# Will this change to a Trainium2 kernel pass its check?

The kernel runs 3 model parts in a row (gptneo, difft, gpt2xl) on the 8 cores of one Trainium2 chip. It is written with Tile and Bass and kept as a source tree under src/, which a build step joins into one file. The check builds it, runs it in the instruction-level simulator with the race detector on, and compares the outputs with a reference. The source before the change passes.

## The change

~~~diff
--- a/src/common/arena.py
+++ b/src/common/arena.py
@@ -22,18 +22,23 @@
         bisect.insort(placed, (at, at + size, born, dies))
         out[name] = at
     return out, max((p[1] for p in placed), default=0)
-def pack(rows, limit=0, tries=400):
-    rng = random.Random(1)
-    names = sorted(rows, key=lambda n: (-(rows[n][2] - rows[n][1] + 1) * rows[n][0], n))
-    best = place(rows, names)
-    for _ in range(tries):
-        if best[1] <= limit:
-            break
-        got = place(rows, names)
-        best = got if got[1] < best[1] else best
-        top = max(names, key=lambda n: got[0][n] + rows[n][0])
-        at = names.index(top)
-        names.insert(rng.randrange(at) if at else 0, names.pop(at))
+def pack(rows, limit=0, seeds=8, tries=1500):
+    best = None
+    for seed in range(1, seeds + 1):
+        rng = random.Random(seed)
+        names = sorted(rows, key=lambda n: ((rows[n][1] - rows[n][2]) * rng.uniform(0.7, 1.3), n))
+        now = place(rows, names)
+        for i in range(tries):
+            best = now if best is None or now[1] < best[1] else best
+            if best[1] <= limit:
+                return best
+            name = rng.choice([n for n in names if now[0][n] + rows[n][0] >= now[1] - BANK])
+            at = names.index(name)
+            trial = names[:at] + names[at + 1 :]
+            trial.insert(rng.randrange(at + 1), name)
+            then = place(rows, trial)
+            if then[1] <= now[1] + 3000 * (1 - i / tries) * rng.random():
+                names, now = trial, then
     return best
 def spans(order):
     first, last = {"start": -1, "end": len(order)}, {"start": -1, "end": len(order)}
--- a/src/common/ctx.py
+++ b/src/common/ctx.py
@@ -1,5 +1,4 @@
 from src.common.world import ACT, ALU
-LAST = {}
 class Ctx:
     def __init__(self, tc, ins, outs, arena):
         self.tc, self.nc, self.ins, self.outs, self.arena = tc, tc.nc, ins, outs, arena
@@ -22,5 +21,5 @@
         return nc.vector.tensor_scalar(out=out, in0=in_, scalar1=scale, scalar2=bias, op0=ALU.mult, op1=ALU.add)
 def chain(nc, out, pairs, first=True, last=True):
     for i, (lhsT, rhs) in enumerate(pairs):
-        LAST["pe"] = nc.tensor.matmul(out, lhsT=lhsT, rhs=rhs, start=first and i == 0, stop=last and i == len(pairs) - 1)
+        nc.tensor.matmul(out, lhsT=lhsT, rhs=rhs, start=first and i == 0, stop=last and i == len(pairs) - 1)
 
--- a/src/common/rows.py
+++ b/src/common/rows.py
@@ -17,5 +17,5 @@
     whole = nc.dram_tensor(f"{chunk.name}_whole", [chunk.tokens, width], BF16)
     rows_to_root(k, whole[:, :], rows, stream, chunk.blocks)
     yield
-    nc.sync.dma_start(out=out[chunk.span, :], in_=whole[:, :])
+    nc.sync.dma_start(out=out[chunk.span, :], in_=whole[:, :], max_dma_last_dim=2048)
 
--- a/src/common/stream.py
+++ b/src/common/stream.py
@@ -1,7 +1,6 @@
-from concourse import mybir
-from src.common.ctx import LAST
 RING = 16
-DESCRIPTOR = 1024
+DEPTH = 3
+ROW = 1024
 class Weight:
     def __init__(self, tiles, each):
         self.tiles, self.each = tiles, each
@@ -12,47 +11,66 @@
     each = -(-kt // pieces)
     return {f"{name}.{i}": ([p, min(each, kt - i * each), c], dtype, f"+{name}", dies) for i in range(pieces)}
 class Ring:
-    def __init__(self, tc, name, count=RING):
-        self.tc, self.sems, self.turn = tc, [tc.alloc_semaphore(f"{name}{i}") for i in range(count)], 0
-    def send(self, tiles, transfers, cap=DESCRIPTOR, after=None):
-        sem = self.sems[self.turn % len(self.sems)]
-        self.turn += 1
-        with self.tc.tile_critical(done={(sem, 16 * len(transfers)): tiles}) as section:
-            for engine, out, src in transfers:
-                engine.dma_start(out=out, in_=src, max_dma_last_dim=cap).then_inc(sem, 16)
-        if after is not None:
-            wait = mybir.DependencyInfo(mybir.DependencyClass.Sync, mybir.DependencyReason.DATA)
-            self.tc.add_manual_dep(section, after.ins.name, wait, reason="a load that starts no earlier, to leave the DMA engines to the exchanges")
+    def __init__(self, tc):
+        self.tc, self.turn, self.slot = tc, 0, 0
+        self.fast = [tc.alloc_semaphore(f"fast{i}") for i in range(RING)]
+        self.paced = [tc.alloc_semaphore(f"paced{i}") for i in range(DEPTH)]
+    def send(self, tiles, transfers, fast=False):
+        sems, first = self.paced, self.slot
+        if fast:
+            sems, first = [self.fast[self.turn % RING]], 0
+            self.turn += 1
+        else:
+            self.slot += len(transfers)
+        done = {}
+        with self.tc.tile_critical(done=done):
+            count = dict.fromkeys(range(len(sems)), 0)
+            for i, (engine, out, src) in enumerate(transfers):
+                s = (first + i) % len(sems)
+                if count[s] and not fast:
+                    engine.wait_ge(sems[s], count[s])
+                engine.dma_start(out=out, in_=src).then_inc(sems[s], 16)
+                count[s] += 16
+            done |= {(sems[s], n): tiles for s, n in count.items() if n}
 class Stream:
     def __init__(self, k):
-        self.k, self.lists, self.ring, self.weights = k, {}, Ring(k.tc, "load"), {}
-    def add(self, name, *sources, turned=False, cap=DESCRIPTOR):
-        self.lists[name] = sources, turned, cap
+        self.k, self.lists, self.ring, self.weights = k, {}, Ring(k.tc), {}
+    def add(self, name, *sources, turned=False):
+        self.lists[name] = sources, turned
     def issue(self, name):
         nc, a = self.k.nc, self.k.arena
         tiles, at, each = [], 0, None
-        sources, turned, cap = self.lists.pop(name)
+        sources, turned = self.lists.pop(name)
         while f"{name}.{len(tiles)}" in a.table:
             piece = f"{name}.{len(tiles)}"
             tile, (p, kt, _) = a.new(piece), a.table[piece][0]
             each = each or kt
             transfers, col = [], 0
             for src in sources:
-                cols = slice(col, col + src.shape[1])
-                col = cols.stop
+                wide = src.shape[1]
                 if turned:
-                    transfers.append((nc.sync, tile[:, :, cols], src.rearrange("(p k) c -> p k c", p=p)[:, at : at + kt, :]))
-                    continue
-                full = min(kt, src.shape[0] // p - at)
-                step = full if src.shape[1] * 2 <= DESCRIPTOR else 1
-                for i in range(0, full, step or 1):
-                    rows = src[(at + i) * p : (at + i + step) * p, :]
-                    transfers.append((nc.sync, tile[:, i : i + step, cols], rows.rearrange("(k p) c -> p k c", p=p)))
-                if full < kt:
-                    rest = src.shape[0] - (at + full) * p
-                    transfers.append((nc.sync, tile[:rest, full, cols], src[(at + full) * p :, :]))
-            self.ring.send([tile], transfers, cap, LAST.get("pe"))
+                    transfers.append((nc.sync, tile[:, :, col : col + wide], src.rearrange("(p k) c -> p k c", p=p)[:, at : at + kt, :]))
+                else:
+                    transfers += [(nc.sync, *t) for t in cut(tile, src, p, kt, at, col)]
+                col += wide
+            self.ring.send([tile], transfers, turned)
             tiles.append(tile)
             at += kt
         self.weights[name] = Weight(tiles, each)
+def cut(tile, src, p, kt, at, col):
+    wide, left = src.shape[1], src.shape[0] - at * p
+    most = ROW // 2
+    step = max(1, most // wide)
+    full = min(kt, left // p)
+    for i in range(0, full, step):
+        n = min(step, full - i)
+        rows = src[(at + i) * p : (at + i + n) * p, :].rearrange("(k p) c -> p k c", p=p)
+        for c in range(0, wide, most):
+            end = min(c + most, wide)
+            yield tile[:, i : i + n, col + c : col + end], rows[:, :, c:end]
+    if full < kt:
+        rest = left - full * p
+        for c in range(0, wide, most):
+            end = min(c + most, wide)
+            yield tile[:rest, full, col + c : col + end], src[(at + full) * p :, c:end]
 
--- a/src/difft/config.py
+++ b/src/difft/config.py
@@ -4,6 +4,6 @@
 HIDDEN, MT = 512, 4
 EPS, SCALE, HEAD_GAIN, CUT = 1e-05, 0.102062073, 0.4, 0.6
 CHUNKS = {"A": Chunk("dA", 0, 1), "B": Chunk("dB", 1, 2), "C": Chunk("dC", 3, 1)}
-PIECES = {"A": 1, "B": 2, "C": 1}
+PIECES = {"A": 1, "B": 1, "C": 1}
 WIDEST = max(c.tokens for c in CHUNKS.values())
 
--- a/src/gpt2xl/cache.py
+++ b/src/gpt2xl/cache.py
@@ -1,18 +1,22 @@
-from src.common.ctx import LAST
 from src.common.world import BF16
 from src.gpt2xl.config import DH, HEADS, PAIRS, SEQS
 from src.gpt2xl.plan import P
 HALF = SEQS // 2
+HEADS_EACH = 8
+def slices(k, t, src, at):
+    for h in range(0, src.shape[1], HEADS_EACH):
+        end = min(h + HEADS_EACH, src.shape[1])
+        yield k.nc.sync, t[:, at + h : at + end, :], src[:, h:end, :]
 def load_keys(k, ring, half):
     src = k.ins[P + "k_past"][half * HALF : (half + 1) * HALF].rearrange("b h s e -> s (b h) e")
     t = k.arena.new("x_k")
-    ring.send([t], [(k.nc.sync, t[:], src)], after=LAST.get("pe"))
+    ring.send([t], list(slices(k, t, src, 0)))
 def load_values(k, ring):
     t, transfers = k.arena.new("x_v"), []
     for b in range(0, SEQS, HALF):
         src = k.ins[P + "v_past"][b : b + HALF].rearrange("b h s e -> s (b h) e")
-        transfers.append((k.nc.sync, t[:, b * HEADS : (b + HALF) * HEADS, :], src))
-    ring.send([t], transfers, after=LAST.get("pe"))
+        transfers += slices(k, t, src, b * HEADS)
+    ring.send([t], transfers)
 def heads_of(j, b):
     at = b * HEADS + 2 * j
     return slice(at, at + (2 if j < PAIRS - 1 else 1))
--- a/src/gptneo/config.py
+++ b/src/gptneo/config.py
@@ -7,5 +7,6 @@
 CHUNKS = {"A": A, "B": B}
 PARTS = {"A": A.part("gA", 0, 2), "B": B.part("gB", 2, 2), "C": B.part("gC", 4, 1)}
 PIECES = 2
+NORM_PIECES = 1
 WHOLE = {"A": "gA", "B": "gB", "C": "gB"}
 
--- a/src/gptneo/mlp.py
+++ b/src/gptneo/mlp.py
@@ -2,21 +2,18 @@
 from src.common.ctx import chain
 from src.common.spread import gathered
 from src.common.world import ACT, F32
-from src.gptneo.config import KT, MT, PARTS, PIECES, WHOLE
-AHEAD = 2
+from src.gptneo.config import KT, MT, NORM_PIECES, PARTS, PIECES, WHOLE
 def up(k, chunk):
     nc, a, n = k.nc, k.arena, chunk.name
     hid, w, b = a.new(f"{n}_hid"), k.w["g_wup"], k.vec["gptneo_b_up"]
-    x = gathered(k, n, KT, PIECES)
-    for m0 in range(0, MT, AHEAD):
-        ms = range(m0, m0 + AHEAD)
-        outs = [a.bank("mm", [128, 8, chunk.own], F32) for _ in ms]
+    x = gathered(k, n, KT, NORM_PIECES)
+    for m in range(MT):
+        out = a.bank("mm", [128, 8, chunk.own], F32)
         for lo, hi in ((0, KT // 2), (KT // 2, KT)):
-            for m, out in zip(ms, outs):
-                chain(nc, out, [(w(kt)[:, m * 128 : (m + 1) * 128], x(kt)) for kt in range(lo, hi)], lo == 0, hi == KT)
-                if hi == KT:
-                    nc.scalar.activation(out=hid[:, m, :, :], in_=out, func=ACT.Gelu_apprx_tanh, bias=b[:, m : m + 1], scale=1.0)
-                yield
+            chain(nc, out, [(w(kt)[:, m * 128 : (m + 1) * 128], x(kt)) for kt in range(lo, hi)], lo == 0, hi == KT)
+            if hi == KT:
+                nc.scalar.activation(out=hid[:, m, :, :], in_=out, func=ACT.Gelu_apprx_tanh, bias=b[:, m : m + 1], scale=1.0)
+            yield
 def down(k, part):
     a = k.arena
     chunk, own = PARTS[part]
--- a/src/gptneo/norm.py
+++ b/src/gptneo/norm.py
@@ -5,10 +5,10 @@
 def load(k, ring, blocks):
     for j in blocks:
         t = k.arena.new(f"g_x{j}")
-        ring.send([t], [(k.nc.sync, t[:], k.ins["gptneo_x"][j * 128 : (j + 1) * 128, :])], cap=4096)
+        ring.send([t], [(k.nc.sync, t[:], k.ins["gptneo_x"][j * 128 : (j + 1) * 128, :])], fast=True)
 def load_gains(k, ring):
     t = k.arena.new("g_gb")
-    ring.send([t], [(k.nc.sync, t[:, i, :], k.ins[f"gptneo_{n}"][:].rearrange("(p k) -> p k", p=128)) for i, n in enumerate(("g_a", "b_a"))])
+    ring.send([t], [(k.nc.sync, t[:, i, :], k.ins[f"gptneo_{n}"][:].rearrange("(p k) -> p k", p=128)) for i, n in enumerate(("g_a", "b_a"))], fast=True)
     k.nc.scalar.copy(out=k.arena.new("g_gbf")[:], in_=t[:])
 def load_own(k):
     nc, x, t = k.nc, k.ins["gptneo_x"], k.arena.new("g_xown")
--- a/src/gptneo/plan.py
+++ b/src/gptneo/plan.py
@@ -1,6 +1,6 @@
 from src.common import partial, spread, stream as st
 from src.common.world import BF16, F32, cut
-from src.gptneo.config import CHUNKS, DH, HEADS, HIDDEN, KT, MT, PARTS, PIECES, WIDTH
+from src.gptneo.config import CHUNKS, DH, HEADS, HIDDEN, KT, MT, NORM_PIECES, PARTS, PIECES, WIDTH
 P = "gptneo_"
 SPEC = {P + n: cut(2, 1) for n in ("w_q", "w_k", "w_v", "w_up")} | {P + n: cut(2, 0) for n in ("w_o", "w_down")} | {P + "b_up": cut(1, 0)}
 VECTORS = ("b_o", "g_m", "b_m", "b_down", "b_up")
@@ -36,7 +36,7 @@
         f"{n}_hid": ([128, MT, 8, c.own], BF16, f"{n}.up", "gA.down" if s == "A" else ("gB.down", "gC.down")),
     }
     TILES |= partial.rows(f"{n}1", c, KT, PIECES, f"{n}.wo", f"{n}.mid")
-    TILES |= spread.rows(n, c, KT, PIECES, f"{n}.mid", f"{n}.up")
+    TILES |= spread.rows(n, c, KT, NORM_PIECES, f"{n}.mid", f"{n}.up")
 for s, (c, _) in PARTS.items():
     n = c.name
     TILES |= {
@@ -46,7 +46,7 @@
     TILES |= partial.rows(f"{n}2", c, KT, PIECES, f"{n}.down", f"{n}.fin")
 def loads(stream, ins):
     for n in ("w_q", "w_k", "w_v"):
-        stream.add("g_" + n.replace("_", ""), ins[P + n], turned=True, cap=4096)
+        stream.add("g_" + n.replace("_", ""), ins[P + n], turned=True)
     for n in ("w_o", "w_up", "w_down"):
         stream.add("g_" + n.replace("_", ""), ins[P + n])
 
--- a/src/gptneo/proj.py
+++ b/src/gptneo/proj.py
@@ -2,7 +2,7 @@
 from src.common.colnorm import ColNorm
 from src.common.spread import Spread
 from src.common.world import ALU
-from src.gptneo.config import EPS, HEADS, KT, PIECES
+from src.gptneo.config import EPS, HEADS, KT, NORM_PIECES, PIECES
 def run(k, chunk):
     a, n = k.arena, chunk.name
     mixT = a.get(f"{n}_mixT")
@@ -13,6 +13,6 @@
     res, x1 = a.get(f"{n}_res"), a.new(f"{n}_x1")
     norm = ColNorm(k, x1[:], a.get("g_mean"), EPS, k.vec["gptneo_g_m"], k.vec["gptneo_b_m"])
     yield from total.add_parts(k, f"{n}1", KT, PIECES, res, x1, norm.add)
-    norm.finish(Spread(k, n, chunk, KT, PIECES))
+    norm.finish(Spread(k, n, chunk, KT, NORM_PIECES))
     nc.vector.tensor_tensor(out=res[:], in0=x1[:], in1=k.vec["gptneo_b_down"].unsqueeze(1).to_broadcast(list(res.shape)), op=ALU.add)
 
--- a/src/order.py
+++ b/src/order.py
@@ -6,32 +6,30 @@
 vec.turn gA.attn*2 gB.norm*5 gA.attn*1 gB.norm*5 gA.attn gB.norm
 g.own
 gA.wo
++g_wdown
 gB.qkv*2 gB.attn*1 gB.qkv*1 gA.mid*2 gB.attn*1 gB.qkv*1 gA.mid gB.qkv
-+g_wdown
 gB.attn*2 gA.up*2 gB.attn*1 gA.up*2 gB.attn*1 gA.up*2 gB.attn*1 gA.up*2 gB.attn
++d_wqkv +d_wo +x_k
 gB.wo d.const
-gA.up*4
-+d_wqkv +d_wo
-gA.up*2 gB.mid*1 gA.up gB.mid*1 gA.down*1 gB.mid gA.down*4
-+x_k
-gA.down
+gA.up*6 gB.mid*1 gA.up gB.mid*1 gA.down*1 gB.mid gA.down
 gB.up*4 gA.fin*2 gB.up*2 gA.fin*1 gB.up*2 x.cache*2 gB.up*2 x.cache*2 gB.up*2 dA.qkv*1 gB.up*2 dA.qkv gB.up
 +d_wgu
-dA.attn*1 gB.down*1 gA.fin*1 dA.attn*1 gB.down*1 gA.fin*1 dA.attn*1 gB.down*1 x.cache*2 dA.attn gB.down*1 dA.wo gB.down
+dA.attn*1 gB.down*1 x.cache*2 dA.attn*1 gB.down*1 gA.fin*1 x.cache*1 dA.attn*1 gB.down*1 gA.fin*1 dA.attn gB.down*1 dA.wo gB.down
 gA.fin
+gC.down*1
 +d_wdown
-gC.down*1 dA.mid*1 gC.down*1 dA.mid gC.down
-gB.fin*2 x.cache*2 gB.fin*1
+dA.mid*1 gC.down*1 dA.mid gC.down
+gB.fin*2 x.cache*2 gB.fin*1 x.cache*1
 dA.up*2 gC.fin*2 dA.up gC.fin*1 dA.down
++x_wqkv
 x.cache gB.fin*1
 dB.qkv*2 dA.fin*1 dB.attn*1 dB.qkv dA.fin*1 dB.attn*1 dC.qkv*1 dA.fin*1 gB.fin*1 dB.attn*1 dC.qkv
-+x_wqkv +x_wo x.bias
++x_wo x.bias +x_v
 gC.fin*1 dC.attn*1 dB.attn*1 gB.fin gC.fin*1 x.qkv*1 dC.attn*1 dB.attn dA.fin dC.attn*1
 dB.wo x.qkv dC.attn gC.fin
-+x_v
++x_wup
 dC.wo
-+x_wup
-x.attn*2 dB.mid*2 x.attn*2 dB.mid x.attn*1 dC.mid*1 x.attn*1
+x.attn*2 dB.mid*1 x.attn*1 dB.mid x.attn*2 dC.mid*1 x.attn*1
 +x_wdown
 dC.mid x.attn
 dB.up*2 x.wo dB.up
@@ -39,7 +37,7 @@
 dB.down
 dC.down
 x.up
-dB.fin*2
+dB.fin*1
 x.down
 dB.fin*2
 dC.fin*3
~~~

## Review

Its largest part is src/common/stream.py, where Ring gains shared paced semaphores with waits inside a critical section. What does the file hold before the change?

~~~text
$ cat -n src/common/stream.py | sed -n '1,60p'
1	from concourse import mybir
2	from src.common.ctx import LAST
3	RING = 16
4	DESCRIPTOR = 1024
5	class Weight:
6	    def __init__(self, tiles, each):
7	        self.tiles, self.each = tiles, each
8	    def __call__(self, kt):
9	        return self.tiles[kt // self.each][:, kt % self.each, :]
10	def rows(name, shape, dtype, dies, pieces=1):
11	    p, kt, c = shape
12	    each = -(-kt // pieces)
13	    return {f"{name}.{i}": ([p, min(each, kt - i * each), c], dtype, f"+{name}", dies) for i in range(pieces)}
14	class Ring:
15	    def __init__(self, tc, name, count=RING):
16	        self.tc, self.sems, self.turn = tc, [tc.alloc_semaphore(f"{name}{i}") for i in range(count)], 0
17	    def send(self, tiles, transfers, cap=DESCRIPTOR, after=None):
18	        sem = self.sems[self.turn % len(self.sems)]
19	        self.turn += 1
20	        with self.tc.tile_critical(done={(sem, 16 * len(transfers)): tiles}) as section:
21	            for engine, out, src in transfers:
22	                engine.dma_start(out=out, in_=src, max_dma_last_dim=cap).then_inc(sem, 16)
23	        if after is not None:
24	            wait = mybir.DependencyInfo(mybir.DependencyClass.Sync, mybir.DependencyReason.DATA)
25	            self.tc.add_manual_dep(section, after.ins.name, wait, reason="a load that starts no earlier, to leave the DMA engines to the exchanges")
26	class Stream:
27	    def __init__(self, k):
28	        self.k, self.lists, self.ring, self.weights = k, {}, Ring(k.tc, "load"), {}
29	    def add(self, name, *sources, turned=False, cap=DESCRIPTOR):
30	        self.lists[name] = sources, turned, cap
31	    def issue(self, name):
32	        nc, a = self.k.nc, self.k.arena
33	        tiles, at, each = [], 0, None
34	        sources, turned, cap = self.lists.pop(name)
35	        while f"{name}.{len(tiles)}" in a.table:
36	            piece = f"{name}.{len(tiles)}"
37	            tile, (p, kt, _) = a.new(piece), a.table[piece][0]
38	            each = each or kt
39	            transfers, col = [], 0
40	            for src in sources:
41	                cols = slice(col, col + src.shape[1])
42	                col = cols.stop
43	                if turned:
44	                    transfers.append((nc.sync, tile[:, :, cols], src.rearrange("(p k) c -> p k c", p=p)[:, at : at + kt, :]))
45	                    continue
46	                full = min(kt, src.shape[0] // p - at)
47	                step = full if src.shape[1] * 2 <= DESCRIPTOR else 1
48	                for i in range(0, full, step or 1):
49	                    rows = src[(at + i) * p : (at + i + step) * p, :]
50	                    transfers.append((nc.sync, tile[:, i : i + step, cols], rows.rearrange("(k p) c -> p k c", p=p)))
51	                if full < kt:
52	                    rest = src.shape[0] - (at + full) * p
53	                    transfers.append((nc.sync, tile[:rest, full, cols], src[(at + full) * p :, :]))
54	            self.ring.send([tile], transfers, cap, LAST.get("pe"))
55	            tiles.append(tile)
56	            at += kt
57	        self.weights[name] = Weight(tiles, each)
~~~

The file shows one semaphore per section and an ordering on the last matmul; the lines did not show other users. Where in src/ are LAST, Ring, send, cap=, DESCRIPTOR, AHEAD, tile_critical, semaphores, PIECES, BANK, or pack( used, so that a stale name or another waiter shows?

~~~text
$ grep -rnE 'LAST|Ring|ring|\.send\(|cap=|DESCRIPTOR|AHEAD|tile_critical|semaphore|wait_ge|then_inc|\bPIECES\b|BANK|pack\(|add_manual_dep' src
src/stages.py:68:        return x_cache.transpose_keys(k, stream.ring)
src/stages.py:83:        return g_norm.load(k, stream.ring, range(2))
src/stages.py:85:        return g_norm.load(k, stream.ring, range(2, 5))
src/stages.py:87:        return g_norm.load_gains(k, stream.ring)
src/stages.py:91:        return x_cache.load_keys(k, stream.ring, 0)
src/stages.py:93:        return x_cache.load_values(k, stream.ring)
src/gptneo/proj.py:5:from src.gptneo.config import EPS, HEADS, KT, PIECES
src/gptneo/proj.py:10:    yield from partial.run(k, chunk, k.w["g_wo"], acts, KT, f"{n}1", PIECES, "av")
src/gptneo/proj.py:15:    yield from total.add_parts(k, f"{n}1", KT, PIECES, res, x1, norm.add)
src/gptneo/proj.py:16:    norm.finish(Spread(k, n, chunk, KT, PIECES))
src/gptneo/norm.py:5:def load(k, ring, blocks):
src/gptneo/norm.py:8:        ring.send([t], [(k.nc.sync, t[:], k.ins["gptneo_x"][j * 128 : (j + 1) * 128, :])], cap=4096)
src/gptneo/norm.py:9:def load_gains(k, ring):
src/gptneo/norm.py:11:    ring.send([t], [(k.nc.sync, t[:, i, :], k.ins[f"gptneo_{n}"][:].rearrange("(p k) -> p k", p=128)) for i, n in enumerate(("g_a", "b_a"))])
src/gptneo/config.py:9:PIECES = 2
src/gptneo/mlp.py:5:from src.gptneo.config import KT, MT, PARTS, PIECES, WHOLE
src/gptneo/mlp.py:6:AHEAD = 2
src/gptneo/mlp.py:10:    x = gathered(k, n, KT, PIECES)
src/gptneo/mlp.py:11:    for m0 in range(0, MT, AHEAD):
src/gptneo/mlp.py:12:        ms = range(m0, m0 + AHEAD)
src/gptneo/mlp.py:24:    yield from partial.run(k, chunk, k.w["g_wdown"], [hid[:, m, :, own] for m in range(MT)], KT, f"{chunk.name}2", PIECES)
src/gptneo/plan.py:3:from src.gptneo.config import CHUNKS, DH, HEADS, HIDDEN, KT, MT, PARTS, PIECES, WIDTH
src/gptneo/plan.py:38:    TILES |= partial.rows(f"{n}1", c, KT, PIECES, f"{n}.wo", f"{n}.mid")
src/gptneo/plan.py:39:    TILES |= spread.rows(n, c, KT, PIECES, f"{n}.mid", f"{n}.up")
src/gptneo/plan.py:46:    TILES |= partial.rows(f"{n}2", c, KT, PIECES, f"{n}.down", f"{n}.fin")
src/gptneo/plan.py:49:        stream.add("g_" + n.replace("_", ""), ins[P + n], turned=True, cap=4096)
src/gptneo/finish.py:2:from src.gptneo.config import KT, PARTS, PIECES, WHOLE
src/gptneo/finish.py:9:    yield from total.add_parts(k, f"{n}2", KT, PIECES, a.get(f"{WHOLE[part]}_res")[:, own, :], y, entry.add)
src/schedule.py:15:BANKS = {"mm": (0, 3, 1), "at": (3, 3, 1), "tp": (6, 2, 1)}
src/schedule.py:29:    arena = Arena(tc, places, tables(), BANKS)
src/common/ctx.py:2:LAST = {}
src/common/ctx.py:25:        LAST["pe"] = nc.tensor.matmul(out, lhsT=lhsT, rhs=rhs, start=first and i == 0, stop=last and i == len(pairs) - 1)
src/common/arena.py:7:BANK = 2048
src/common/arena.py:25:def pack(rows, limit=0, tries=400):
src/common/arena.py:60:        self.offsets, self.high = pack(rows, CAPACITY)
src/common/arena.py:74:        flat = self.ps.tile([128, each * BANK // 4], F32, name=f"ps_{group}", tag=group, bufs=count, offset=first * BANK)
src/common/colnorm.py:57:            spread.send(piece, h)
src/common/stream.py:2:from src.common.ctx import LAST
src/common/stream.py:4:DESCRIPTOR = 1024
src/common/stream.py:14:class Ring:
(76 lines in all)
~~~

The cut-off list shows LAST set in src/common/ctx.py line 25 and the table BANKS in src/schedule.py line 15; it did not show all users. The change adds a function cut to src/common/stream.py while src/gptneo/plan.py takes cut from src/common/world.py. Does src/build.py keep such names apart?

~~~text
$ cat -n src/build.py | sed -n '1,80p'
1	"""Joins the modules under src/ into the graded kernel file: python src/build.py [output file].
2	
3	The modules import each other as usual, by full path: "from src.common.arena import place", "from src.common import arena".
4	The walk starts at src/main.py. In the joined file each module's top-level names get the module's path as a prefix, so two
5	modules may use the same name. Not supported: "import *", imports of src modules inside a function, look-ups of a
6	module's names by string (globals(), getattr on a module), assignments to another module's names.
7	"""
8	import ast
9	import json
10	import sys
11	from pathlib import Path
12	
13	SRC = Path(__file__).resolve().parent
14	NAME = (SRC / "NAME").read_text().strip()
15	FUNCS = (ast.FunctionDef, ast.AsyncFunctionDef, ast.Lambda)
16	COMPS = (ast.ListComp, ast.SetComp, ast.DictComp, ast.GeneratorExp)
17	
18	
19	def path_of(module):
20	    return SRC.parent / (module.replace(".", "/") + ".py")
21	
22	
23	def bound(nodes):
24	    """Names that these statements bind in their own scope."""
25	    out, todo = set(), list(nodes)
26	    while todo:
27	        n = todo.pop()
28	        if isinstance(n, (ast.FunctionDef, ast.AsyncFunctionDef, ast.ClassDef)):
29	            out.add(n.name)
30	        elif isinstance(n, (ast.Import, ast.ImportFrom)):
31	            out |= {(a.asname or a.name).split(".")[0] for a in n.names}
32	        elif isinstance(n, COMPS):
33	            todo += [x for x in ast.walk(n) if isinstance(x, ast.NamedExpr)]
34	        elif not isinstance(n, ast.Lambda):
35	            if isinstance(n, ast.Name) and not isinstance(n.ctx, ast.Load):
36	                out.add(n.id)
37	            if isinstance(n, (ast.ExceptHandler, ast.MatchAs, ast.MatchStar)) and n.name:
38	                out.add(n.name)
39	            todo += ast.iter_child_nodes(n)
40	    return out
41	
42	
43	class Module:
44	    def __init__(self, name):
45	        self.name, self.text = name, path_of(name).read_text()
46	        self.tree = ast.parse(self.text, str(path_of(name)))
47	        self.prefix = "" if name == "src.main" else name.removeprefix("src.").replace(".", "_") + "__"
48	        self.names, self.modules, self.drop, self.edits, self.strong, self.futures = {}, {}, [], [], set(), []
49	        for n in ast.walk(self.tree):
50	            ours = isinstance(n, ast.ImportFrom) and (n.level or (n.module or "").split(".")[0] == "src")
51	            ours = ours or isinstance(n, ast.Import) and any(a.name.split(".")[0] == "src" for a in n.names)
52	            if ours and (n not in self.tree.body or getattr(n, "level", 0)):
53	                sys.exit(f"{path_of(name)}:{n.lineno}: import src modules at the top of the file, by full path")
54	            if ours:
55	                self.drop.append(n)
56	                for a in n.names:
57	                    if isinstance(n, ast.Import):
58	                        if not a.asname:
59	                            sys.exit(f"{path_of(name)}:{n.lineno}: write 'import {a.name} as x'")
60	                        self.modules[a.asname] = a.name
61	                    elif path_of(f"{n.module}.{a.name}").exists():
62	                        self.modules[a.asname or a.name] = f"{n.module}.{a.name}"
63	                    else:
64	                        self.names[a.asname or a.name] = (n.module, a.name, n.lineno)
65	            elif isinstance(n, ast.ImportFrom) and n.module == "__future__":
66	                self.drop.append(n)
67	        self.own = bound(n for n in self.tree.body if n not in self.drop)
68	        self.imports = list(dict.fromkeys([m for m, _, _ in self.names.values()] + list(self.modules.values())))
69	
70	    def resolve(self, name, at):
71	        if name in self.own:
72	            return self.name, self.prefix + name
73	        if name not in self.names:
74	            sys.exit(f"{at}: {self.name} has no name {name}")
75	        module, there, line = self.names[name]
76	        return load(module).resolve(there, f"{path_of(self.name)}:{line}")
77	
78	    def edit(self, line, col, old, new):
79	        if new != old:
80	            self.edits.append((line, col, old, new))
~~~

Lines 4 and 5 of src/build.py answer this: two modules may use the same name. The memory hazard remains: src/common/arena.py packs tiles by lifetimes taken from the order. How do spans, births, deaths and Arena.new guard reuse of bytes between tiles?

~~~text
$ cat -n src/common/arena.py | sed -n '1,80p'
1	import bisect
2	import math
3	import random
4	from concourse import mybir
5	from src.common.world import F32
6	ALIGN = 32
7	BANK = 2048
8	CAPACITY = 212_800
9	def size_of(shape, dtype, bufs):
10	    per = math.prod(shape[1:]) * mybir.dt.size(dtype)
11	    return (per + ALIGN - 1) // ALIGN * ALIGN * bufs
12	def place(rows, names):
13	    placed, out = [], {}
14	    for name in names:
15	        size, born, dies = rows[name]
16	        at = 0
17	        for off, end, b, d in placed:
18	            if b <= dies and born <= d:
19	                if off - at >= size:
20	                    break
21	                at = max(at, end)
22	        bisect.insort(placed, (at, at + size, born, dies))
23	        out[name] = at
24	    return out, max((p[1] for p in placed), default=0)
25	def pack(rows, limit=0, tries=400):
26	    rng = random.Random(1)
27	    names = sorted(rows, key=lambda n: (-(rows[n][2] - rows[n][1] + 1) * rows[n][0], n))
28	    best = place(rows, names)
29	    for _ in range(tries):
30	        if best[1] <= limit:
31	            break
32	        got = place(rows, names)
33	        best = got if got[1] < best[1] else best
34	        top = max(names, key=lambda n: got[0][n] + rows[n][0])
35	        at = names.index(top)
36	        names.insert(rng.randrange(at) if at else 0, names.pop(at))
37	    return best
38	def spans(order):
39	    first, last = {"start": -1, "end": len(order)}, {"start": -1, "end": len(order)}
40	    for i, (stage, _) in enumerate(order):
41	        first.setdefault(stage, i)
42	        last[stage] = i
43	    return first, last
44	def rows_of(order, tables):
45	    first, last = spans(order)
46	    table, rows = {}, {}
47	    for part in tables:
48	        for name, (shape, dtype, born, dies, *rest) in part.items():
49	            assert name not in table, name
50	            bufs = rest[0] if rest else 1
51	            table[name] = (shape, dtype, bufs)
52	            end = max(last[d] for d in (dies if isinstance(dies, tuple) else (dies,)))
53	            rows[name] = (size_of(shape, dtype, bufs), first[born], end)
54	            assert first[born] <= end, name
55	    return table, rows
56	class Arena:
57	    def __init__(self, tc, order, tables, banks):
58	        self.tc, self.banks, self.last = tc, banks, {}
59	        self.table, rows = rows_of(order, tables)
60	        self.offsets, self.high = pack(rows, CAPACITY)
61	        assert self.high <= CAPACITY, f"arena: {self.high} bytes of {CAPACITY}"
62	    def open(self, stack):
63	        self.sb = stack.enter_context(self.tc.tile_pool(name="arena", bufs=1))
64	        self.ps = stack.enter_context(self.tc.psum_pool(name="banks", bufs=1))
65	    def new(self, name):
66	        shape, dtype, bufs = self.table[name]
67	        tile = self.sb.tile(list(shape), dtype, name=name, tag=name, bufs=bufs, offset=self.offsets[name])
68	        self.last[name] = tile
69	        return tile
70	    def get(self, name):
71	        return self.last[name] if name in self.last else self.new(name)
72	    def bank(self, group, shape, dtype):
73	        first, count, each = self.banks[group]
74	        flat = self.ps.tile([128, each * BANK // 4], F32, name=f"ps_{group}", tag=group, bufs=count, offset=first * BANK)
75	        if dtype != F32:
76	            flat = flat[:].bitcast(dtype)
77	        flat = flat[: shape[0], : math.prod(shape[1:])]
78	        if len(shape) == 2:
79	            return flat
80	        names = "abcd"[: len(shape) - 1]
~~~

src/build.py prefixes the top-level names of every module but src.main, so the two functions named cut stay apart; src/common/arena.py lets bytes be shared where lifetimes in the order are disjoint. Open hazards: reuse of paced semaphores between sections, the mutated done dictionary, tile waits, engine order. Where do the libraries define tile_critical and done?

~~~text
$ grep -rnE 'tile_critical|\bdone\b|critical_done|def wait_ge|max_dma_last_dim' lib/concourse
(library or docs, not printed)
~~~

The search pointed to lib/concourse/tile_rust.pyi line 849 for tile_critical with done as a dictionary of semaphore and count. When is that dictionary read, may one semaphore serve several sections, and what do the text there and the lines after it say of waits inside the body?

~~~text
$ cat -n lib/concourse/tile_rust.pyi | sed -n '840,915p'
(library or docs, not printed)
~~~

Lines 840 to 915 of lib/concourse/tile_rust.pyi give tile_critical its signature and no behaviour, so the time at which done is read stays open. Which pages under docs/ describe done, reuse of its semaphores by later sections, and waits placed inside a critical body?

~~~text
$ grep -rnE 'done=|tile_critical' docs
(library or docs, not printed)
~~~

The grep pointed to docs/trainium-docs/programming-models/02-tile.md lines 118 to 160: values in done count from a section's entry and sections may share a semaphore. Do those lines also make each body's waits relative, and what do they demand before a shared semaphore may be raised again?

~~~text
$ cat -n docs/trainium-docs/programming-models/02-tile.md | sed -n '116,178p'
(library or docs, not printed)
~~~

The page showed done read at closing and, for a semaphore listed there, the body's own wait_ge on a constant raised by the count at entry and an increment from the same core held back while an earlier section's total on it is still outstanding; the paced semaphores are listed. Open: memory fit, banks held across yields, step counts of x.cache, exchange pieces. How does src/gpt2xl/cache.py consume x_k and yield?

~~~text
$ cat -n src/gpt2xl/cache.py | sed -n '1,60p'
1	from src.common.ctx import LAST
2	from src.common.world import BF16
3	from src.gpt2xl.config import DH, HEADS, PAIRS, SEQS
4	from src.gpt2xl.plan import P
5	HALF = SEQS // 2
6	def load_keys(k, ring, half):
7	    src = k.ins[P + "k_past"][half * HALF : (half + 1) * HALF].rearrange("b h s e -> s (b h) e")
8	    t = k.arena.new("x_k")
9	    ring.send([t], [(k.nc.sync, t[:], src)], after=LAST.get("pe"))
10	def load_values(k, ring):
11	    t, transfers = k.arena.new("x_v"), []
12	    for b in range(0, SEQS, HALF):
13	        src = k.ins[P + "v_past"][b : b + HALF].rearrange("b h s e -> s (b h) e")
14	        transfers.append((k.nc.sync, t[:, b * HEADS : (b + HALF) * HEADS, :], src))
15	    ring.send([t], transfers, after=LAST.get("pe"))
16	def heads_of(j, b):
17	    at = b * HEADS + 2 * j
18	    return slice(at, at + (2 if j < PAIRS - 1 else 1))
19	def groups():
20	    for j in range(PAIRS):
21	        for b in range(SEQS):
22	            yield j * SEQS + b, heads_of(j, b)
23	def transpose_keys(k, ring):
24	    nc, a = k.nc, k.arena
25	    kT = a.new("x_kT")
26	    view = kT[:].rearrange("p (j b) s -> p j b s", b=SEQS)
27	    for half in range(2):
28	        raw = a.get("x_k")
29	        for j0 in range(0, PAIRS, 2):
30	            pairs = range(j0, min(j0 + 2, PAIRS))
31	            ps = a.bank("tp", [128, len(pairs), HALF, 128], BF16)
32	            for j in pairs:
33	                for b in range(HALF):
34	                    heads = heads_of(j, b)
35	                    wide = (heads.stop - heads.start) * DH
36	                    nc.tensor.transpose(ps[:wide, j - j0, b, :], raw[:, heads, :].rearrange("s h e -> s (h e)"), a.get("ident")[:])
37	            k.evac(view[:wide, j0 : pairs.stop, half * HALF : (half + 1) * HALF, :], ps[:wide], on="a")
38	            if half == 0 and pairs.stop == PAIRS:
39	                load_keys(k, ring, 1)
40	            yield
~~~

The lines showed x_k filled twice, the second load inside the step loop of x.cache after the first half, one step per at most two pairs, and each tp bank evacuated before the yield. Open: exhausted stages, fit of the arena, exchange pieces. How does src/schedule.py run the steps and build the arena?

~~~text
$ cat -n src/schedule.py | sed -n '1,70p'
1	from contextlib import ExitStack
2	from src import order, stages
3	from src.common import colnorm, consts, rownorm, rsqrt, vectors
4	from src.common.arena import Arena
5	from src.common.ctx import Ctx
6	from src.common.order import parse, play
7	from src.common.stream import Stream
8	from src.common.vectors import Vectors
9	from src.common.world import ENGINES
10	from src.difft import enter as d_enter
11	from src.difft import plan as d_plan
12	from src.gpt2xl import enter as x_enter
13	from src.gpt2xl import plan as x_plan
14	from src.gptneo import plan as g_plan
15	BANKS = {"mm": (0, 3, 1), "at": (3, 3, 1), "tp": (6, 2, 1)}
16	ORDERED = {ENGINES.PE, ENGINES.Activation, ENGINES.DVE, ENGINES.SP}
17	def tables():
18	    return [consts.TILES, rownorm.TILES, colnorm.TILES, rsqrt.TILES, vectors.TILES, g_plan.TILES, d_plan.TILES, x_plan.TILES]
19	def constants(k):
20	    ins = k.ins
21	    consts.build(k)
22	    k.vec = Vectors(k)
23	    named = lambda layer, names: {layer + n: ins[layer + n] for n in names}
24	    k.vec.load(0, named(g_plan.P, g_plan.VECTORS) | named(d_plan.P, d_plan.VECTORS))
25	    k.vec.load(1, named(x_plan.P, x_plan.VECTORS))
26	    consts.averager(k, "g_mean", 2048)
27	def run(tc, ins, outs):
28	    places = parse(order.TEXT)
29	    arena = Arena(tc, places, tables(), BANKS)
30	    k = Ctx(tc, ins, outs, arena)
31	    with ExitStack() as stack:
32	        arena.open(stack)
33	        stream = Stream(k)
34	        k.w = stream.weights
35	        for loads in (g_plan.loads, d_plan.loads, x_plan.loads):
36	            loads(stream, ins)
37	        stack.enter_context(tc.manual_schedule(engines=ORDERED))
38	        with tc.nc.named_scope("start"):
39	            constants(k)
40	        play(k, places, stages.make(k, stream))
~~~

The run traces PE, Activation, DVE and SP in order, with mm at banks 0 to 2, at 3 to 5 and tp 6 to 7; exhausted steps lie in src/common/order.py, which those lines did not show. Open: NORM_PIECES of 1. How does src/common/spread.py size, send and count its pieces?

~~~text
$ cat -n src/common/spread.py | sed -n '1,70p'
1	from src.common.exchange import all_gather
2	from src.common.world import BF16
3	def rows(name, chunk, tiles, pieces, made, used):
4	    per = tiles // pieces
5	    out = {}
6	    for i in range(pieces):
7	        out[f"{name}_h{i}"] = ([128, per, chunk.own], BF16, made, used)
8	        out[f"{name}_all{i}"] = ([128, 8, per, chunk.own], BF16, made, used)
9	    return out
10	class Spread:
11	    def __init__(self, k, name, chunk, tiles, pieces):
12	        self.k, self.name, self.chunk, self.pieces, self.per = k, name, chunk, pieces, tiles // pieces
13	    def tiles(self, piece):
14	        return slice(piece * self.per, (piece + 1) * self.per)
15	    def new(self, piece):
16	        return self.k.arena.new(f"{self.name}_h{piece}")[:]
17	    def send(self, piece, h):
18	        every = self.k.arena.new(f"{self.name}_all{piece}")
19	        all_gather(self.k, every[:].rearrange("p r m t -> p r (m t)"), h.rearrange("p m t -> p (m t)"), (self.chunk.name, piece))
20	def gathered(k, name, tiles, pieces):
21	    every = [k.arena.get(f"{name}_all{i}") for i in range(pieces)]
22	    per = tiles // pieces
23	    return lambda kt: every[kt // per][:, :, kt % per, :]
~~~

The lines showed that one piece gives one tile h0 and one tile all0, sized from the same count in rows, Spread and gathered. all_gather writes into other cores' memory under a key of chunk and piece. How does src/common/exchange.py guard those bytes and its semaphores on all cores before sending?

~~~text
$ cat -n src/common/exchange.py | sed -n '1,80p'
1	from src.common.world import GROUPS
2	def _send(k, got, sent, stream, **pattern):
3	    sync = got if got.ndim > 1 else got.unsqueeze(1)
4	    with k.tc.collective(replica_groups=GROUPS, shared_outs=[sync], sems=1, stream=stream) as cc:
5	        (recv,) = cc.sems
6	        inc = cc.remote_dma_broadcast_einops(got, sent, remote_sem=recv, **pattern)
7	        cc.wait_inc(recv, inc, acquire=[sync])
8	def all_gather(k, got, sent, stream):
9	    _send(k, got, sent, stream, repeat="R p f -> S p R f")
10	def all_to_all(k, got, sent, stream):
11	    _send(k, got, sent, stream, rearrange="R p S f -> S p R f")
12	def rows_to_root(k, got, sent, stream, blocks):
13	    _send(k, got, sent, stream, repeat="R (j t) d -> S (j R t) d", sizes={"j": blocks})
14	def gather_tokens(k, got, sent, stream):
15	    _send(k, got, sent, stream, repeat="R t d -> S (R t) d")
16	def scatter_sequences(k, got, sent, stream):
17	    _send(k, got, sent, stream, rearrange="R (S b) (q c) -> S b (q R c)", sizes={"q": 3})
18	def gather_columns(k, got, sent, stream):
19	    _send(k, got, sent, stream, repeat="R p c -> S p (R c)")
~~~

src/common/exchange.py showed each send inside tc.collective with the destination in shared_outs and one semaphore taken from cc.sems, so the kernel keeps no peer count itself. Arena fit, the step play in src/common/order.py, PSUM holds outside the read files, and the 2048 cap were not read and stay open. Does the changed kernel pass?

## Verdict

1. The change paces loads on three shared semaphores, drops the LAST dependency, reorders stages, replaces the packer and lowers piece counts.
2. Semaphores: before, each section used one of 16. Now paced sections share three. For a semaphore listed in done, 02-tile.md lines 147 and 157 give counts from section entry, constant body waits offset by the count at entry, and the same core's increments held back while an earlier section's total is outstanding. A paced body waits for each transfer before reusing its semaphore, and a fast section lists only its total. The dictionary is new per section and read at closing. Closed.
3. Engine order: src/schedule.py lines 16 and 37 trace SP in order. A load waits for earlier work on its tile, and LAST only delayed loads. No cycle was seen.
4. x_k: src/gpt2xl/cache.py lines 28 to 40 issue the second load after the first half's transposes; the tp bank is evacuated before each yield. Closed for that stage.
5. PSUM: new up takes one mm bank and finishes it in two steps; old up held two. Other stages' holds were not read. Open, likely harmless.
6. Exchanges: rows, Spread and gathered use NORM_PIECES alike; exchange.py lines 4 to 7 leave guarding to tc.collective. The difft piece count was not traced. Likely safe.
7. Memory weighs most: arena.py line 61 asserts 212,800 bytes, while several loads start earlier. Lifetimes come from the order, so sharing is disjoint, but the fit is open. The wider search likely meets it.

Forecast: passes.

## The check

~~~text
tile_stack_gptneo_difft_gpt2xl.py: 45 modules, 1515 lines
Relative error of output 0 in the simulator: 4.206e-03
Relative error of output 1 in the simulator: 5.975e-03
Relative error of output 2 in the simulator: 7.247e-03
1 passed
~~~

## What the pass rests on

The kernel passed with relative errors of 4.206e-03, 5.975e-03 and 7.247e-03, so the packed arena fits and the open PSUM, piece and cap hazards did not fire in this run. A paced section now finishes a tile through up to three semaphores. Does the run fail when a tile is listed under only the first of them?

In Ring.send of src/common/stream.py a paced section spreads its transfers over up to three semaphores, and done lists the tile under each one used, so a reader waits for all of them. The patch keeps every count but lists the tile under the first transfer's semaphore alone. Transfers on the other two can then be in flight when the tile's reader starts. The kernel should fail with a data race between a load's write and a read of that tile, reported by the race detector as RaceCondition.

~~~diff
--- a/src/common/stream.py
+++ b/src/common/stream.py
@@ -31,7 +31,7 @@
                     engine.wait_ge(sems[s], count[s])
                 engine.dma_start(out=out, in_=src).then_inc(sems[s], 16)
                 count[s] += 16
-            done |= {(sems[s], n): tiles for s, n in count.items() if n}
+            done |= {(sems[s], n): tiles if s == first % len(sems) else [] for s, n in count.items() if n}
 class Stream:
     def __init__(self, k):
         self.k, self.lists, self.ring, self.weights = k, {}, Ring(k.tc), {}
~~~

The build should succeed, and the simulator should stop with a RaceCondition between a paced DMA write and a read of a tile loaded through several semaphores, likely a weight tile or x_k.

~~~text
tile_stack_gptneo_difft_gpt2xl.py: 45 modules, 1515 lines
E   concourse.bass_interp.WorkerRaceCondition: Worker process crashed during simulation: 1 (exit code 1), 2 (exit code 1), 3 (exit code 1), 4 (exit code 1), 5 (exit code 1), 6 (exit code 1), 7 (exit code 1), 8 (exit code 1)
E   Worker 1 raised bass_rust.RaceCondition: Single-core race (core 0)
E   READ(g_wo.0_536) without proper synchronization with prior op WRITE(g_wo.0_536) that updates paced1 to 48, but this READ only waited on paced1 >= 32. The prior op is SDMA packets on HWDGE queue of SP (qSPDynamicHW) engines 0,1,2,3,4,5,6,7,8,9,10,11,12,13,14,15 (#20 on engine 0).
E   Prior Instruction I-551 :  SP DMACopy wait:S[paced1]>=32 out=[dt.bfloat16@g_wo.0_536_set+3584:[[4096, 128], [1, 512]]] in=[dt.bfloat16@gptneo_w_o_set+263680:[[2048, 128], [1, 512]]] queue=qSPDynamicHW mode=Copy oob_is_err=True cce_op=AluOpType.bypass single_packet=False ant_dge_precooked=True  update:S[paced1]+=16 layer=timed_kernel/g_wo
E   Current Instruction I-6043 :  PE Ldweights in=[dt.bfloat16@g_wo.0_536_set+3584:[[4096, 128], [1, 128]]] tile_size=(128, 128) tile_position=(0, 0)  layer=timed_kernel/gA.wo
E   Prior WRITE AP: PhysicalAccessPattern(ap=[[4096, 128], [1, 512]], offset=3584, dtype=dt.bfloat16, dynamic_ap_info=None, memref='g_wo.0_536', memsetref='g_wo.0_536_set', shape_register=None, bass_ap=None)
E   Current READ AP: PhysicalAccessPattern(ap=[[4096, 128], [1, 128]], offset=3584, dtype=dt.bfloat16, dynamic_ap_info=None, memref='g_wo.0_536', memsetref='g_wo.0_536_set', shape_register=None, bass_ap=None)
E   Shadow view of prior WRITE:276
E   Shadow view of current READ:558
E   Prior Instruction Traceback:
E     File "test_sim_stack_gptneo_difft_gpt2xl.py", line 1161, in test_tile_stack_gptneo_difft_gpt2xl
E       _rtest()
E     File "test_sim_stack_gptneo_difft_gpt2xl.py", line 867, in test_tile_stack_gptneo_difft_gpt2xl
E       _ret = tile_stack_gptneo_difft_gpt2xl_kernel(tc, ins, outs)
E     File "src/main.py:8, in tile_stack_gptneo_difft_gpt2xl_kernel
E       schedule__run(tc, ins, outs)
E     File "src/schedule.py:40, in schedule__run
E       common_order__play(k, places, stages__make(k, stream))
E     File "src/common/order.py:17, in common_order__play
E       next(live[stage])
E     File "src/stages.py:24, in stages__once
E       f()
E     File "src/stages.py:98, in <lambda>
E       return stages__once(lambda: stages__load(k, stream, name[1:]))
E     File "src/stages.py:94, in stages__load
E       return stream.issue(tile)
E     File "src/common/stream.py:56, in issue
E       self.ring.send([tile], transfers, turned)
E     File "src/common/stream.py:32, in send
E       engine.dma_start(out=out, in_=src).then_inc(sems[s], 16)
E   Current Instruction Traceback:
E     File "test_sim_stack_gptneo_difft_gpt2xl.py", line 1161, in test_tile_stack_gptneo_difft_gpt2xl
E       _rtest()
E     File "test_sim_stack_gptneo_difft_gpt2xl.py", line 867, in test_tile_stack_gptneo_difft_gpt2xl
E       _ret = tile_stack_gptneo_difft_gpt2xl_kernel(tc, ins, outs)
E     File "src/main.py:8, in tile_stack_gptneo_difft_gpt2xl_kernel
E       schedule__run(tc, ins, outs)
E     File "src/schedule.py:40, in schedule__run
E       common_order__play(k, places, stages__make(k, stream))
E     File "src/common/order.py:17, in common_order__play
...
E     File "src/common/ctx.py:24, in common_ctx__chain
E       nc.tensor.matmul(out, lhsT=lhsT, rhs=rhs, start=first and i == 0, stop=last and i == len(pairs) - 1)
E   caused by RuntimeError: in instruction I-6043: OpDebugInfo(OpDebugInfoData { op_name: None, tensorizer_id: None, filename: Some("tile_stack_gptneo_difft_gpt2xl.py"), lineno: Some(150), bass_funcname: Some("common_ctx__chain"), kernel_name: Some("test_tile_stack_gptneo_difft_gpt2xl:timed_kernel/gA.wo"), 
E   (The other workers' errors are in this exception's `raised`, and on stderr.)
1 failed
~~~

## Why

In src/common/stream.py, the changed Ring.send spreads a paced section's transfers over up to three semaphores and lists the tile in done under each one used, at that section's full count there. This kernel passed. With the counts kept but the tile listed under the first transfer's semaphore alone, the run stopped with RaceCondition: a PE Ldweights in gA.wo read g_wo.0 with paced1 waited for only to 32, while the SP DMA that wrote those bytes raised paced1 to 48. The runs do not isolate the waits inside the body, the packer, the new order or the piece counts. To carry away: in the source before the change and in the version that passed, Ring.send listed its tile under every semaphore its transfers raised, at the full count; the version that listed it under only the first of several raced on g_wo.0.

Read before the verdict: src/common/stream.py:1-60, src/build.py:1-80, src/common/arena.py:1-80, lib/concourse/tile_rust.pyi:840-915, docs/trainium-docs/programming-models/02-tile.md:116-178, src/gpt2xl/cache.py:1-60, src/schedule.py:1-70, src/common/spread.py:1-70, src/common/exchange.py:1-80.
